# Will this change to a Trainium2 kernel pass its check?

The kernel runs 3 model parts in a row (persimmon, moonl, qwen317) on the 8 cores of one Trainium2 chip. It is written with Tile and Bass and kept as a source tree under src/, which a build step joins into one file. The check builds it, runs it in the instruction-level simulator with the race detector on, and compares the outputs with a reference. The source before the change passes.

## The change

~~~diff
--- a/src/common/places.py
+++ b/src/common/places.py
@@ -6,7 +6,7 @@
     "ident": _const(0, 256), "mask": _const(256, 256), "ones": _const(512, 256), "pick": _const(768, 32),
     "first_rows": _const(8096, 4096),
     "vec": _const(800, 480), "eps": (32 / 1024, 1280 / 1024, 1312 / 1024), "own16": _const(1344, 32), "own": _const(1376, 192),
-    "source": _const(9248, 96), "vec_rows": _const(1632, 256), "vec_raw": _const(1888, 32), "vec_down": _const(1920, 64), "same32": _const(9344, 256), "pick_i": _const(2848, 1152),
+    "source": _const(9248, 96), "vec_rows": _const(1632, 256), "vec_raw": _const(1888, 32), "vec_down": _const(1920, 64), "pick_i": _const(2848, 1152),
     "stats": (160 / 1024, *((2144 + 160 * i) / 1024 for i in range(4))),
     "rows": _const(4000, 4096),
     "x_own": _const(8096, 4096),
@@ -49,7 +49,7 @@
     "k_past": (4, A + 10, W + 106.5, W + 84, W + 110.5), "v_past": (16, W),
     "q_kT": (8, W + 16, A + 24), "q_w_qkv": (16, W + 60), "q_w_o": (8, W + 76),
     "q_x_own": (0.75, A + 9.25), "q_mine": (1 / 32, A + 9), "q_xT_own": (0.375, W + 119), "q_xT": _const(4000, 3072), "q_yT": (0.375, W + 119.5),
-    "q_sqT": (3, W + 121), "q_h": (1, W + 31), "q_hi": (1, W + 32), "q_lo": (1, W + 33), "q_part": (1, W + 35), "q_arrived": (8, W + 36), "q_y2": (1, W + 44), "q_one": (0.125, W + 45),
+    "q_sqT": (3, W + 121), "q_h": (4, W + 31), "q_part": (1, W + 35), "q_arrived": (8, W + 36), "q_y2": (1, W + 44), "q_one": (0.125, W + 45),
     "q_qk": (1, W + 45.125), "q_u": (1, W + 46.125), "q_t": (1, W + 28), "q_sq2": (1, W + 29), "q_qkv": (0.75, W + 30),
     "q_qm": (1, A + 10), "q_p": (1, A + 11), "q_pT": (1, A + 12), "q_dot": (0.5, A + 13), "q_fresh": (0.0625, A + 13.5),
     "q_mix": (0.1875, A + 13.625),
--- a/src/qwen317/heads.py
+++ b/src/qwen317/heads.py
@@ -3,18 +3,9 @@
 from src.common.types import ACT, ALU, BF, F32
 from src.qwen317 import config as c
 def project(ctx, plan):
-    plan.four = Banks(ctx, "q_qkv", [5]).next([c.ROWS, 4 * c.HEAD], F32)
+    ps = Banks(ctx, "q_qkv", [5]).next([c.ROWS, 4, c.HEAD], F32)
     for k in range(c.KT):
-        g = k % c.GROUPS
-        ctx.nc.tensor.matmul(plan.four[32 * g : 32 * g + 32, :], plan.h[:, k, :], plan.w_qkv[:, k, :], start=k < c.GROUPS,
-                             stop=k >= c.KT - c.GROUPS)
-def add_groups(ctx, plan):
-    nc, hi, lo = ctx.nc, *(ctx.tile(name, [c.ROWS, 4 * c.HEAD], BF) for name in ("q_hi", "q_lo"))
-    nc.scalar.copy(hi[:], plan.four[:])
-    nc.vector.tensor_tensor(lo[:], plan.four[:], hi[:], ALU.subtract)
-    ps = Banks(ctx, "q_qkv", [7]).next([c.ROWS, 4, c.HEAD], F32)
-    for n, half in enumerate((hi, lo)):
-        nc.tensor.matmul(ps[:].rearrange("p a c -> p (a c)"), plan.same[:], half[:], start=n == 0, stop=n == 1)
+        ctx.nc.tensor.matmul(ps[:], plan.h[:, k, :], plan.w_qkv[:, k, :], start=k == 0, stop=k == c.KT - 1)
     return ps
 def norm_and_turn(ctx, plan, ps):
     nc, one = ctx.nc, plan.one
--- a/src/qwen317/loads.py
+++ b/src/qwen317/loads.py
@@ -15,9 +15,11 @@
     ctx.stream.rows(plan.w_o, ctx.ins["qwen317_w_o"], order="(k p) c -> p k c")
 def cache(ctx, name):
     return ctx.ins[f"qwen317_{name}_past"].rearrange("b h (p s) e -> p b (h s) e", s=c.ST)
-def values(ctx, plan):
-    plan.v_past = ctx.tile("v_past", [P, c.BATCH, c.ST, c.HEAD], BF)
-    ctx.stream.load(plan.v_past, *((plan.v_past[:, b : b + 8], cache(ctx, "v")[:, b : b + 8]) for b in (0, 8)))
+def values(ctx, plan, half):
+    if half == 0:
+        plan.v_past = ctx.tile("v_past", [P, c.BATCH, c.ST, c.HEAD], BF)
+    some = slice(8 * half, 8 * half + 8)
+    ctx.stream.load(plan.v_past, (plan.v_past[:, some], cache(ctx, "v")[:, some]))
 def keys(ctx, quarter):
     k_past = ctx.tile("k_past", [P, 4, c.ST, c.HEAD], BF)
     ctx.stream.load(k_past, (k_past[:], cache(ctx, "k")[:, 4 * quarter : 4 * quarter + 4]))
@@ -48,10 +50,6 @@
     by_four = plan.own_row[:].rearrange("p (d e f) -> p d e f", d=2, f=4)
     for n in range(c.GROUPS):
         where(by_four[:, :, :, n], [[-16, 2], [-4, 4]], -33 * n, 1, ALU.not_equal, 1.0)
-    plan.same = ctx.tile("same32", [P, P], BF)
-    g.memset(plan.same[:], 0.0)
-    for n in range(1 - c.GROUPS, c.GROUPS):
-        where(plan.same[:], [[-1, P]], 32 * n, 1, ALU.not_equal, 1.0)
     g.memset(plan.head[:], 0.0)
     for n in range(c.ROWS // 16):
         block = ctx.tile("head_block", [P, 1], F32)
--- a/src/qwen317/take.py
+++ b/src/qwen317/take.py
@@ -27,12 +27,12 @@
     for r in range(CORES):
         nc.tensor.matmul(ps[:], ctx.const.ident[:], plan.xT[:, r, :], start=r == 0, stop=r == CORES - 1)
     y = ctx.tile("q_yT", [P, n], BF)
-    plan.h, plan.squares = ctx.tile("q_h", [P, c.KT, c.PAIR], BF), ctx.tile("q_sqT", [P, BLOCKS, c.ROWS], BF)
+    plan.h, plan.squares = ctx.tile("q_h", [P, c.KT, c.ROWS], BF), ctx.tile("q_sqT", [P, BLOCKS, c.ROWS], BF)
     by_block, times = (lambda tile: tile[:].rearrange("p (k b) -> p k b", b=c.BATCH)), c.ROWS // c.BATCH
     for k in range(c.KT):
         if k == 4:
             nc.vector.tensor_copy(y[:], ps[:])
-        values = by_block(ps if k < 4 else y)[:, k % BLOCKS, :].unsqueeze(1).broadcast_to([P, c.HEADS_A_KEY, c.BATCH])
+        values = by_block(ps if k < 4 else y)[:, k % BLOCKS, :].unsqueeze(1).broadcast_to([P, times, c.BATCH])
         nc.vector.tensor_scalar_mul(plan.h[:, k, :].rearrange("p (r b) -> p r b", b=c.BATCH), values, ctx.const.col("qwen317_g_a", k))
     nc.scalar.activation(plan.squares[:].rearrange("p k (r b) -> p k r b", b=c.BATCH),
                          by_block(y).unsqueeze(2).broadcast_to([P, BLOCKS, times, c.BATCH]), ACT.Square)
--- a/src/schedule.py
+++ b/src/schedule.py
@@ -90,8 +90,7 @@
     output.store(plan.hg_arrived)
     ctx.stage()
     q_loads.weights(ctx, after, "kv")
-    q_loads.values(ctx, after)
-    q_loads.output(ctx, after)
+    q_loads.values(ctx, after, 0)
     m_up.run(ctx, plan)
     ctx.stage()
 def moonl_ends_and_qwen(ctx, before, plan):
@@ -99,13 +98,16 @@
     m_down.begin(ctx, before)
     with ctx.tc.manual_schedule(engines=ENGINES):
         take.part(ctx, plan, before.hid_last, before.w_down)
+        ctx.stream.hold(plan.arrived)
+        q_loads.values(ctx, plan, 1)
+        q_loads.output(ctx, plan)
         out.prepare(ctx, plan)
         m_down.tile(ctx, before, 0)
         m_down.tile(ctx, before, 1)
         take.total(ctx, plan)
-        q_heads.project(ctx, plan)
+        ps = q_heads.project(ctx, plan)
         take.norm(ctx, plan)
-        q_heads.norm_and_turn(ctx, plan, q_heads.add_groups(ctx, plan))
+        q_heads.norm_and_turn(ctx, plan, ps)
         m_down.send(ctx, before, "m_down", (0, 1), ctx.trigger)
         m_down.tile(ctx, before, 4)
         m_down.send(ctx, before, "m_down_2", (4,))
@@ -118,8 +120,9 @@
         q_attention.softmax(ctx, plan, s)
         m_down.tile(ctx, before, 3, ("act",))
         m_down.send(ctx, before, "m_down_3", (2, 3))
-        m_down.collect(ctx, before, (4,))()
+        add = m_down.collect(ctx, before, (4,))
         q_attention.mix(ctx, plan)
+        add()
         out.begin(ctx, plan, before.y)
         out.send(ctx, plan, before.y)
         m_down.collect(ctx, before, (2, 3))()
~~~

## Review

The diff moves the load of the second half of v_past and that of w_o behind ctx.stream.hold(plan.arrived), and moves m_down.collect's closure past q_attention.mix. Where are hold, collect, values, output, add_groups, plan.four and plan.same defined and used in src/?

~~~text
$ grep -rnE 'def hold|\.hold\(|def collect|collect\(|values\(ctx|q_loads\.|add_groups|plan\.four|plan\.same|same32|v_past|w_o\b|c\.PAIR|HEADS_A_KEY' src
src/qwen317/config.py:1:BATCH, WIDTH, HEAD, PAST, HEADS_A_KEY = 16, 2048, 128, 512, 2
src/qwen317/config.py:8:PAIR = HEADS_A_KEY * BATCH
src/qwen317/config.py:14:    "qwen317_k_past": (None, EIGHT, None, None), "qwen317_v_past": (None, EIGHT, None, None), "qwen317_w_o": (EIGHT, None),
src/qwen317/attention.py:9:    plan.qm, dot = ctx.tile("q_qm", [P, c.BATCH, c.PAIR], BF), ctx.tile("q_dot", [c.ROWS, c.HEAD], F32)
src/qwen317/attention.py:10:    nc.vector.tensor_tensor(plan.qm[:], ps[:, : c.PAIR].unsqueeze(1).broadcast_to([P, c.BATCH, c.PAIR]), plan.of_batch[:], ALU.mult)
src/qwen317/attention.py:22:    plan.p, plan.fresh = ctx.tile("q_p", [c.ROWS, c.PAST], BF), ctx.tile("q_fresh", [c.ROWS, c.PAIR], BF)
src/qwen317/attention.py:45:                nc.tensor.matmul(out[:, :, b], plan.v_past[:, b, k, :], by_head[:, k, b % c.GROUPS, :, b], start=False,
src/qwen317/loads.py:14:    plan.w_o = ctx.tile("q_w_o", [P, c.HEADS_A_KEY, c.WIDTH], BF)
src/qwen317/loads.py:15:    ctx.stream.rows(plan.w_o, ctx.ins["qwen317_w_o"], order="(k p) c -> p k c")
src/qwen317/loads.py:18:def values(ctx, plan):
src/qwen317/loads.py:19:    plan.v_past = ctx.tile("v_past", [P, c.BATCH, c.ST, c.HEAD], BF)
src/qwen317/loads.py:20:    ctx.stream.load(plan.v_past, *((plan.v_past[:, b : b + 8], cache(ctx, "v")[:, b : b + 8]) for b in (0, 8)))
src/qwen317/loads.py:37:    plan.of_batch, plan.source = ctx.tile("of_batch", [P, c.BATCH, c.PAIR], BF), ctx.tile("source", [P, 3 * OWN], BF)
src/qwen317/loads.py:38:    plan.own_row, plan.head = ctx.tile("own_row", [P, c.PAIR], BF), ctx.tile("head", [P, 2], F32)
src/qwen317/loads.py:42:    for d in range(c.HEADS_A_KEY):
src/qwen317/loads.py:51:    plan.same = ctx.tile("same32", [P, P], BF)
src/qwen317/loads.py:52:    g.memset(plan.same[:], 0.0)
src/qwen317/loads.py:54:        where(plan.same[:], [[-1, P]], 32 * n, 1, ALU.not_equal, 1.0)
src/qwen317/take.py:30:    plan.h, plan.squares = ctx.tile("q_h", [P, c.KT, c.PAIR], BF), ctx.tile("q_sqT", [P, BLOCKS, c.ROWS], BF)
src/qwen317/take.py:35:        values = by_block(ps if k < 4 else y)[:, k % BLOCKS, :].unsqueeze(1).broadcast_to([P, c.HEADS_A_KEY, c.BATCH])
src/qwen317/heads.py:6:    plan.four = Banks(ctx, "q_qkv", [5]).next([c.ROWS, 4 * c.HEAD], F32)
src/qwen317/heads.py:9:        ctx.nc.tensor.matmul(plan.four[32 * g : 32 * g + 32, :], plan.h[:, k, :], plan.w_qkv[:, k, :], start=k < c.GROUPS,
src/qwen317/heads.py:11:def add_groups(ctx, plan):
src/qwen317/heads.py:13:    nc.scalar.copy(hi[:], plan.four[:])
src/qwen317/heads.py:14:    nc.vector.tensor_tensor(lo[:], plan.four[:], hi[:], ALU.subtract)
src/qwen317/heads.py:17:        nc.tensor.matmul(ps[:].rearrange("p a c -> p (a c)"), plan.same[:], half[:], start=n == 0, stop=n == 1)
src/qwen317/out.py:23:            nc.tensor.matmul(ps[32 * a : 32 * a + 32, :], plan.mix[:, at : at + 32], plan.w_o[:, d, lo : lo + HALF],
src/moonl/down.py:32:def collect(ctx, plan, tiles):
src/moonl/query.py:25:    plan.rotT = ctx.tile("m_rotT", [P, c.TILES, c.PAIRS, 16], BF)
src/moonl/query.py:26:    ps = Banks(ctx, "m_rotT", [3]).next([P, c.PAIRS, n], BF)
src/moonl/query.py:27:    for a in range(c.PAIRS):
src/moonl/query.py:32:    plan.qL, ring = ctx.tile("m_qL", [P, c.LT, c.TILES, 2, c.PAIRS, 16], BF), Banks(ctx, "m_qL", [0, 1, 2, 4, 5])
src/moonl/query.py:35:            ps = ring.next([P, c.PAIRS, n], F32)
src/moonl/query.py:36:            for a in range(c.PAIRS):
src/moonl/plan.py:3:        self.w_o = []
src/moonl/attention.py:26:        out = ps_m.next([P, 2, c.PAIRS, 16], F32)
src/moonl/attention.py:32:    plan.mixL = ctx.tile("m_mixL", [P, c.LT, 2, c.PAIRS, c.MY_TOKENS], BF)
src/moonl/loads.py:16:    tile = ctx.tile("m_w_o", [P, c.KT, 512], BF)
src/moonl/loads.py:17:    ctx.stream.rows(tile, ctx.ins["moonl_w_o"][:, 512 * a : 512 * a + 512], order="(k p) c -> p k c")
src/moonl/loads.py:18:    plan.w_o.append(tile)
(75 lines in all)
~~~

The grep gave collect at src/moonl/down.py:32 and values at src/qwen317/loads.py:18, but its 40-line limit cut off hold. The schedule hunk of the diff moves loads and the add. In which order do the stages of src/schedule.py stand around them?

~~~text
$ cat -n src/schedule.py | sed -n '66,145p'
66	    with ctx.tc.manual_schedule(engines={mybir.EngineType.PE}):
67	        query.run(ctx, plan, lambda: latent.turn_all(ctx, plan))
68	        finish_before()
69	    output = exchange.Publish(ctx, "0", 0, plan.y0, [(0, p.TILES)])
70	    output.send()
71	    ctx.stream.hold(plan.lat_arrived)
72	    keys = [q_loads.keys(ctx, quarter) for quarter in range(4)]
73	    m_loads.gate_up(ctx, plan)
74	    m_loads.down(ctx, plan)
75	    q_loads.weights(ctx, after, "q")
76	    m_attention.run(ctx, plan)
77	    m_attention.lift(ctx, plan)
78	    ctx.stage()
79	    m_oproj.run(ctx, plan)
80	    ctx.stage()
81	    ring = Banks(ctx, "kT", [2, 3])
82	    for quarter in range(4):
83	        q_loads.turn_keys(ctx, after, quarter, keys[quarter], ring)
84	        if quarter == 0:
85	            m_oproj.residual(ctx, plan)
86	    ctx.stage()
87	    take.prepare(ctx, after, plan.x3_hi, plan.x3_lo)
88	    ctx.stage()
89	    ctx.stream.hold(plan.hg_arrived)
90	    output.store(plan.hg_arrived)
91	    ctx.stage()
92	    q_loads.weights(ctx, after, "kv")
93	    q_loads.values(ctx, after)
94	    q_loads.output(ctx, after)
95	    m_up.run(ctx, plan)
96	    ctx.stage()
97	def moonl_ends_and_qwen(ctx, before, plan):
98	    ctx.const.log_and_exp(ctx)
99	    m_down.begin(ctx, before)
100	    with ctx.tc.manual_schedule(engines=ENGINES):
101	        take.part(ctx, plan, before.hid_last, before.w_down)
102	        out.prepare(ctx, plan)
103	        m_down.tile(ctx, before, 0)
104	        m_down.tile(ctx, before, 1)
105	        take.total(ctx, plan)
106	        q_heads.project(ctx, plan)
107	        take.norm(ctx, plan)
108	        q_heads.norm_and_turn(ctx, plan, q_heads.add_groups(ctx, plan))
109	        m_down.send(ctx, before, "m_down", (0, 1), ctx.trigger)
110	        m_down.tile(ctx, before, 4)
111	        m_down.send(ctx, before, "m_down_2", (4,))
112	        q_attention.queries(ctx, plan)
113	        m_down.collect(ctx, before, (0, 1))()
114	        exchange.publish(ctx, "1_a", 1, before.y, [(0, 2)])
115	        ctx.stage()
116	        m_down.tile(ctx, before, 2, ("act",))
117	        s = q_attention.scores(ctx, plan)
118	        q_attention.softmax(ctx, plan, s)
119	        m_down.tile(ctx, before, 3, ("act",))
120	        m_down.send(ctx, before, "m_down_3", (2, 3))
121	        m_down.collect(ctx, before, (4,))()
122	        q_attention.mix(ctx, plan)
123	        out.begin(ctx, plan, before.y)
124	        out.send(ctx, plan, before.y)
125	        m_down.collect(ctx, before, (2, 3))()
126	        exchange.publish(ctx, "1_b", 1, before.y, [(2, 4)], direct=True)
127	        warm.pe(ctx, 4, before.w_down[:, 0, :512], 2)
128	        out.store(ctx, plan)
129	def run(ctx):
130	    first, second = Persimmon(), Moonl()
131	    finish, third = persimmon(ctx, first, second)
132	    moonl(ctx, second, third, finish)
133	    moonl_ends_and_qwen(ctx, second, third)
~~~

The earlier grep gave collect at src/moonl/down.py:32, whose returned closure the diff now calls after q_attention.mix. Which tiles, banks, semaphores and engines do collect and its closure take?

~~~text
$ cat -n src/moonl/down.py | sed -n '1,60p'
1	from src.common import order, sums
2	from src.common.arena import Banks
3	from src.common.exchange import Exchange
4	from src.common.pipeline import Pipeline
5	from src.common.types import ALU, BF, F32, OWN, P
6	from src.moonl import config as c
7	def begin(ctx, plan):
8	    plan.arrived = {i: ctx.tile("m_arrived", [P, c.WIDTH], BF) for i in range(c.TILES)}
9	    plan.y, plan.parts = ctx.tile("m_y1", [c.MY_TOKENS, c.WIDTH], BF), {}
10	    plan.pipe, plan.ring, plan.sums = Pipeline(ctx, "m_down"), Banks(ctx, "m_down", (0, 2, 3)), Banks(ctx, "m_sum", [6, 7, 1])
11	def tile(ctx, plan, i, engines=("act", "dve")):
12	    nc, part = ctx.nc, ctx.tile("m_part", [P, c.WIDTH], BF)
13	    banks = [plan.ring.next([P, 512], F32) for _ in range(c.WIDTH // 512)]
14	    with plan.pipe.section() as s:
15	        for a, y in enumerate(banks):
16	            cols = slice(512 * a, 512 * a + 512)
17	            for k in range(c.HT):
18	                last = nc.tensor.matmul(y[:], plan.hid[:, k, i].rearrange("p r j -> p (r j)"), plan.w_down[:, k, cols],
19	                                        start=k == 0, stop=k == c.HT - 1)
20	            engine = engines[(a + i) % len(engines)]
21	            s.wait(engine, "full", s.add("full", last))
22	            s.add(engine, nc.scalar.mul(part[:, cols], y[:], 0.5) if engine == "act" else nc.vector.tensor_scalar_mul(part[:, cols], y[:], 0.5))
23	        s.finish([plan.hid, plan.w_down], "full")
24	        s.finish([part, *banks], "act", "dve")
25	    plan.parts[i] = part
26	def send(ctx, plan, stream, tiles, behind=None):
27	    with Exchange(ctx, [plan.arrived[i][:] for i in tiles], stream) as ex:
28	        for i in tiles:
29	            ex.scatter(plan.arrived[i][:], plan.parts[i][:], "R (S j) f -> S (R j) f", j=OWN)
30	            if behind is not None:
31	                order.behind(ctx, ex.trigger, behind, "the decode layer's rows go first")
32	def collect(ctx, plan, tiles):
33	    n, lo, hi = c.MY_TOKENS, 32 * (OWN * min(tiles) // 32), OWN * (max(tiles) + 1)
34	    ys = [plan.sums.next([n, 512], F32) for _ in range(c.WIDTH // 512)]
35	    for a, y in enumerate(ys):
36	        sums.groups(ctx, y, lambda i: plan.arrived[i][:, 512 * a : 512 * a + 512], tiles, False)
37	    def add():
38	        for a, y in enumerate(ys):
39	            cols = slice(512 * a, 512 * a + 512)
40	            ctx.nc.vector.tensor_tensor(plan.y[lo:hi, cols], y[lo:hi, :], plan.x3[lo:hi, cols], ALU.add)
41	    return add
~~~

The schedule shows both calls in moonl_ends_and_qwen, and down.py:34 takes y tiles from the ring on banks 6, 7 and 1 (line 10), added later by the closure at lines 37 to 40. What does Banks in src/common/arena.py, imported at down.py:2, do when bank or tile space is taken again?

~~~text
$ cat -n src/common/arena.py | sed -n '1,75p'
1	from contextlib import ExitStack
2	from src.common.places import PLACES, SBUF_KB
3	KB = 1024
4	BANK = 2 * KB
5	SIZE = {"bfloat16": 2, "float32": 4}
6	class Arena:
7	    def __init__(self, tc):
8	        self.stack, self.count, self.turns = ExitStack(), 0, {}
9	        self.sb = self.stack.enter_context(tc.sbuf_pool(name="arena", bufs=1))
10	        self.ps = self.stack.enter_context(tc.psum_pool(name="banks", bufs=1))
11	    def _tag(self, name):
12	        self.count += 1
13	        return f"{name}_{self.count}"
14	    def tile(self, name, shape, dtype):
15	        size, *slots = PLACES[name]
16	        turn = self.turns[name] = self.turns.get(name, -1) + 1
17	        offset, need = int(slots[turn % len(slots)] * KB), SIZE[dtype.name]
18	        for n in shape[1:]:
19	            need *= n
20	        assert need <= size * KB and offset + need <= SBUF_KB * KB and offset % 32 == 0, (name, need, size, offset)
21	        return self.sb.tile(shape, dtype, name=name, tag=self._tag(name), offset=offset)
22	    def bank(self, name, shape, dtype, bank):
23	        return self.ps.tile(shape, dtype, name=name, tag=self._tag(name), offset=bank * BANK)
24	    def close(self):
25	        self.stack.close()
26	class Banks:
27	    def __init__(self, ctx, name, banks):
28	        self.mem, self.name, self.banks, self.turn = ctx.mem, name, list(banks), 0
29	    def next(self, shape, dtype):
30	        bank = self.banks[self.turn % len(self.banks)]
31	        self.turn += 1
32	        return self.mem.bank(self.name, shape, dtype, bank)
~~~

Lines 32 to 41 of src/moonl/down.py show y tiles left live until the closure, which the diff runs after q_attention.mix. Which PSUM banks and engines do scores, softmax and mix in src/qwen317/attention.py use?

~~~text
$ cat -n src/qwen317/attention.py | sed -n '1,60p'
1	from src.common import evac
2	from src.common.arena import Banks
3	from src.common.types import ACT, ALU, AX, BF, F32, P
4	from src.qwen317 import config as c
5	def queries(ctx, plan):
6	    nc, one = ctx.nc, plan.one
7	    ps = Banks(ctx, "q_qT", [5]).next([P, c.ROWS], BF)
8	    nc.tensor.transpose(ps[:], plan.qkv[:, 0, :], ctx.const.ident[:])
9	    plan.qm, dot = ctx.tile("q_qm", [P, c.BATCH, c.PAIR], BF), ctx.tile("q_dot", [c.ROWS, c.HEAD], F32)
10	    nc.vector.tensor_tensor(plan.qm[:], ps[:, : c.PAIR].unsqueeze(1).broadcast_to([P, c.BATCH, c.PAIR]), plan.of_batch[:], ALU.mult)
11	    nc.vector.tensor_tensor(dot[:], plan.qkv[:, 0, :], plan.qkv[:, 1, :], ALU.mult)
12	    nc.vector.reduce_sum(one[:, 12:13], dot[:], axis=AX.X)
13	def scores(ctx, plan):
14	    s = Banks(ctx, "q_s", [4]).next([c.ROWS, c.PAST], F32)
15	    for b in range(c.BATCH):
16	        g = b % c.GROUPS
17	        ctx.nc.tensor.matmul(s[32 * g : 32 * g + 32, :], plan.qm[:, b, :], plan.kT[b // 8][:, b % 8, :], start=b < c.GROUPS,
18	                             stop=b >= c.BATCH - c.GROUPS)
19	    return s
20	def softmax(ctx, plan, s):
21	    nc, one = ctx.nc, plan.one
22	    plan.p, plan.fresh = ctx.tile("q_p", [c.ROWS, c.PAST], BF), ctx.tile("q_fresh", [c.ROWS, c.PAIR], BF)
23	    nc.vector.reduce_max(one[:, 13:14], s[:], axis=AX.X)
24	    nc.vector.tensor_scalar(one[:, 14:15], one[:, 13:14], one[:, 12:13], -1.0, ALU.max, ALU.mult)
25	    nc.scalar.activation(plan.p[:], s[:], ACT.Exp, bias=one[:, 14:15], scale=1.0, accum_out=one[:, 15:16])
26	    nc.scalar.activation(one[:, 16:17], one[:, 12:13], ACT.Exp, bias=one[:, 14:15], scale=1.0)
27	    nc.vector.tensor_tensor(one[:, 17:18], one[:, 15:16], one[:, 16:17], ALU.add)
28	    nc.vector.reciprocal(one[:, 18:19], one[:, 17:18])
29	    nc.vector.tensor_scalar_mul(plan.p[:], plan.p[:], one[:, 18:19])
30	    nc.vector.tensor_scalar(plan.fresh[:], plan.own_row[:], one[:, 16:17], one[:, 18:19], ALU.mult, ALU.mult)
31	def mix(ctx, plan):
32	    nc = ctx.nc
33	    ring, pT = Banks(ctx, "q_pT", [4, 1]), ctx.tile("q_pT", [P, c.ST, c.ROWS], BF)
34	    for k, on in ((0, "act"), (2, "dve")):
35	        ps = ring.next([P, 2, c.ROWS], BF)
36	        for a in range(2):
37	            nc.tensor.transpose(ps[:, a, :], plan.p[:, 128 * (k + a) : 128 * (k + a) + 128], ctx.const.ident[:])
38	        evac.copy(ctx, pT[:, k : k + 2, :], ps[:], on=on)
39	    out = Banks(ctx, "q_mix", [5]).next([P, 2, c.BATCH], F32)
40	    nc.tensor.matmul(out[:].rearrange("p d b -> p (d b)"), plan.qkv[:, 2, :], plan.fresh[:], start=True, stop=False)
41	    by_head = pT[:].rearrange("p k (g d b) -> p k g d b", g=c.GROUPS, d=2)
42	    for ks in ((0, 1), (2, 3)):
43	        for b in range(c.BATCH):
44	            for k in ks:
45	                nc.tensor.matmul(out[:, :, b], plan.v_past[:, b, k, :], by_head[:, k, b % c.GROUPS, :, b], start=False,
46	                                 stop=b == c.BATCH - 1 and k == c.ST - 1)
47	    plan.mix = ctx.tile("q_mix", [P, 5 * c.BATCH], BF)
48	    nc.gpsimd.memset(plan.mix[:], 0.0)
49	    evac.copy(ctx, plan.mix[:, 16:80].rearrange("p (d z b) -> p d z b", d=2, b=c.BATCH)[:, :, 0, :], out[:], on="act")
~~~

The places hunk of the diff widens q_h to four units at W + 31 and removes q_hi, q_lo and same32. Which other tiles are placed in those units and around q_h in src/common/places.py?

~~~text
$ cat -n src/common/places.py | sed -n '1,80p'
1	SBUF_KB = 207.5
2	W, A = 16.5, 145.0
3	def _const(byte, size):
4	    return (size / 1024, byte / 1024)
5	CONST = {
6	    "ident": _const(0, 256), "mask": _const(256, 256), "ones": _const(512, 256), "pick": _const(768, 32),
7	    "first_rows": _const(8096, 4096),
8	    "vec": _const(800, 480), "eps": (32 / 1024, 1280 / 1024, 1312 / 1024), "own16": _const(1344, 32), "own": _const(1376, 192),
9	    "source": _const(9248, 96), "vec_rows": _const(1632, 256), "vec_raw": _const(1888, 32), "vec_down": _const(1920, 64), "same32": _const(9344, 256), "pick_i": _const(2848, 1152),
10	    "stats": (160 / 1024, *((2144 + 160 * i) / 1024 for i in range(4))),
11	    "rows": _const(4000, 4096),
12	    "x_own": _const(8096, 4096),
13	    "q_raw": _const(8096, 1024), "own_row": _const(9120, 64), "head": _const(9184, 32), "head_block": _const(9216, 32),
14	    "table": _const(12192, 3072), "swing": _const(15264, 1536),
15	    "m_turn_k": _const(12192, 512), "m_turn_q": _const(12704, 512), "m_cs": _const(13216, 256),
16	    "q_table": _const(13472, 2048), "of_batch": _const(15520, 1024),
17	}
18	PERSIMMON = {
19	    "w_qk_in": (4, *(W + 24 + 4 * n for n in range(4))), "w_v_in": (4, W + 40, W + 44), "w_qkv": (24, W),
20	    "w_o": (16, *(W + 24 + 16 * a for a in range(4))),
21	    "w_up": (16, *(W + 88.5 + 16 * m for m in range(2))),
22	    "w_down": (8, W, W + 8, W + 16, W + 120.5),
23	    "h": (24, A), "b_qkv": (1.5, A + 59.5), "bias": (1.5, W + 124.5), "moments": (1 / 32, 1568 / 1024, 1600 / 1024, 2784 / 1024, 2816 / 1024), "b_col": (1, A + 57),
24	    "x_half": (2, W + 88.5, W + 90.5), "x": (4, *(W + 92.5 + 4 * i for i in range(5))), "n1": (4, *(W + 112.5 + 4 * i for i in range(3))),
25	    "qT": (6, A + 24), "kT": (3, A + 30), "v": (3, A + 33), "sq": (2, A + 36), "qn": (2, A + 38, A + 40), "turned": (1, A + 42, A + 43),
26	    "tmp": (2, A + 44), "p": (1.5, A + 47, A + 48.5, A + 50), "pT": (1.5, A + 51.5, A + 53, A + 54.5),
27	    "one": (1 / 32, *(A + 56 + i / 32 for i in range(15))), "mix_out": (3, A + 56.5), "mix_in": (3, A + 59.5),
28	    "cs": (0.375, A + 46), "gain_swap": (0.125, A + 46.375), "gains": (0.25, A + 46.5), "gain_row": (0.25, A + 46.75),
29	    "shift": (1 / 32, A + 56.5 - 1 / 32), "minus_mean": (1 / 32, A + 46.75), "unit": (0.1875, A + 46.5), "shift_row": (0.75, W + 126.5),
30	    "sq2": (3, A + 51), "x1_hi": (3, A + 56.5), "x1_lo": (3, A + 32), "mean2": (0.375, A + 45), "root2": (0.375, A + 45.375),
31	    "x1": (8, A + 24), "h2": (3, A + 36), "h2_all": (9, A, A + 3, A + 9, A + 15),
32	    "hid": (12, A + 39), "relu": (1.5, A + 51, A + 52.5, A + 54), "y0": (4, A + 51),
33	    "part": (6, A + 56, A + 32), "arrived": (6, *(A + 6 * a for a in range(4))),
34	}
35	MOONL = {
36	    "m_w_q": (54, W + 24), "m_w_kv": (10.5, W + 78),
37	    "m_w_lift": (18, W + 88.5), "m_w_kT": (9, W + 106.5),
38	    "m_w_o": (12, W, W + 12, A + 39),
39	    "m_w_gu": (24, W + 24), "m_w_down": (12, W + 48),
40	    "m_n1": (3, W + 115.5), "m_h": (2, W + 118.5), "m_lat_own": (1, W + 120.5), "m_lat": (5, A), "m_latT": (5, A + 5),
41	    "m_qT": (2, A + 10), "m_rot": (1.5, A + 12), "m_t1": (3, A + 13.5), "m_t2": (3, W + 121.5), "m_rotT": (1, W + 124.5),
42	    "m_qL": (5.75, A + 32), "m_p": (1.25, A + 56, A + 57.25, A + 58.5), "m_pT": (2, A + 18, A + 20), "m_mixL": (5.75, A + 24),
43	    "m_mixT": (2, A + 30), "m_one": (1 / 32, *(A + 55 + i / 32 for i in range(16))), "m_sq": (1, A + 38),
44	    "m_x3": (6, A + 32), "m_h3": (2, A), "m_sqT": (2, A + 2), "m_x3_hi": (2, A + 4), "m_x3_lo": (2, A + 6), "m_root": (0.5, A + 8), "m_h3_all": (7.5, W + 88.5, W + 91, W + 96),
45	    "m_hid": (5, A + 44), "m_hid_last": (0.125, A + 8.5), "m_th": (1.25, A + 10, A + 11.25), "m_gate": (1.25, A + 12.5, A + 13.75),
46	    "m_part": (3, W + 103.5, W + 88.5, A + 55, A + 58, W + 91.5), "m_arrived": (3, A, A + 3, A + 6, A + 16, A + 19), "m_y1": (3, W + 116),
47	}
48	QWEN = {
49	    "k_past": (4, A + 10, W + 106.5, W + 84, W + 110.5), "v_past": (16, W),
50	    "q_kT": (8, W + 16, A + 24), "q_w_qkv": (16, W + 60), "q_w_o": (8, W + 76),
51	    "q_x_own": (0.75, A + 9.25), "q_mine": (1 / 32, A + 9), "q_xT_own": (0.375, W + 119), "q_xT": _const(4000, 3072), "q_yT": (0.375, W + 119.5),
52	    "q_sqT": (3, W + 121), "q_h": (1, W + 31), "q_hi": (1, W + 32), "q_lo": (1, W + 33), "q_part": (1, W + 35), "q_arrived": (8, W + 36), "q_y2": (1, W + 44), "q_one": (0.125, W + 45),
53	    "q_qk": (1, W + 45.125), "q_u": (1, W + 46.125), "q_t": (1, W + 28), "q_sq2": (1, W + 29), "q_qkv": (0.75, W + 30),
54	    "q_qm": (1, A + 10), "q_p": (1, A + 11), "q_pT": (1, A + 12), "q_dot": (0.5, A + 13), "q_fresh": (0.0625, A + 13.5),
55	    "q_mix": (0.1875, A + 13.625),
56	}
57	PLACES = CONST | PERSIMMON | MOONL | QWEN
~~~

The lines answer the bank question: q_pT in attention.py:33 uses banks 4 and 1, m_sum uses 6, 7 and 1, while arena.py:23 only passes a fixed offset. m_sum y in bank 1 would still await its add on DVE. What does Tile do when a tile is placed on a live one, and is an error or a wait produced?

~~~text
$ grep -rnE '[Rr]elease|deadlock|overlap|stale|already freed' docs
(library or docs, not printed)
~~~

The question of what hold does is still open, since the first grep cut off its definition, and the diff adds ctx.stream.hold(plan.arrived). Where are hold, load, rows, the moonl width, ENGINES and the qwen arrived tile defined?

~~~text
$ grep -rnE 'def hold|def load|def rows|\.hold\(|plan\.arrived|WIDTH, |WIDTH =|def groups|ENGINES =|ROWS.* = |KT.* = |def copy|"q_arrived"|"q_part"' src
src/qwen317/config.py:1:BATCH, WIDTH, HEAD, PAST, HEADS_A_KEY = 16, 2048, 128, 512, 2
src/qwen317/config.py:5:KT = WIDTH // 128
src/qwen317/config.py:9:ROWS = GROUPS * PAIR
src/qwen317/take.py:16:    ps, count = Banks(ctx, "q_part", [1]).next([P, BLOCKS, c.BATCH], F32), hid.shape[1]
src/qwen317/take.py:23:    plan.arrived = exchange.gather(ctx, "take", plan.xT[:], own[:].rearrange("p k b -> p (k b)"))
src/qwen317/out.py:10:    plan.parts = ctx.tile("q_arrived", [P, CORES, HALF], BF)
src/qwen317/out.py:25:    plan.part = ctx.tile("q_part", [P, HALF], BF)
src/moonl/down.py:8:    plan.arrived = {i: ctx.tile("m_arrived", [P, c.WIDTH], BF) for i in range(c.TILES)}
src/moonl/down.py:27:    with Exchange(ctx, [plan.arrived[i][:] for i in tiles], stream) as ex:
src/moonl/down.py:29:            ex.scatter(plan.arrived[i][:], plan.parts[i][:], "R (S j) f -> S (R j) f", j=OWN)
src/moonl/down.py:36:        sums.groups(ctx, y, lambda i: plan.arrived[i][:, 512 * a : 512 * a + 512], tiles, False)
src/moonl/config.py:2:TOKENS, WIDTH, HEADS, NOPE, ROT, LAT, HIDDEN = 640, 1536, 12, 128, 64, 384, 4096
src/moonl/config.py:7:KT = WIDTH // 128
src/moonl/config.py:11:ROWS = PAIRS * OWN
src/schedule.py:40:    ctx.stream.hold(plan.hg_arrived)
src/schedule.py:51:def load_ahead(ctx, before, plan, a):
src/schedule.py:53:        ctx.stream.hold(before.sent[a])
src/schedule.py:71:    ctx.stream.hold(plan.lat_arrived)
src/schedule.py:89:    ctx.stream.hold(plan.hg_arrived)
src/common/sums.py:1:def groups(ctx, y, arrived, tiles, begun):
src/common/stream.py:9:    def hold(self, wait):
src/common/stream.py:11:    def load(self, tile, *pieces):
src/common/stream.py:19:    def rows(self, tile, weight, step=None, order="(p k) c -> p k c", view=None):
src/common/evac.py:2:def copy(ctx, out, in_, scale=None, on=None):
src/common/consts.py:4:ROWS = [("persimmon_g_a", 16), ("persimmon_b_a", 16)]
src/common/consts.py:48:    def load_later(self, ctx):
src/common/places.py:52:    "q_sqT": (3, W + 121), "q_h": (1, W + 31), "q_hi": (1, W + 32), "q_lo": (1, W + 33), "q_part": (1, W + 35), "q_arrived": (8, W + 36), "q_y2": (1, W + 44), "q_one": (0.125, W + 45),
src/common/types.py:7:ENGINES = {mybir.EngineType.PE, mybir.EngineType.Activation, mybir.EngineType.DVE}
src/common/softmax.py:9:def rows(ctx, p, s, one):
src/persimmon/down.py:25:    sums.groups(ctx, y, lambda i: plan.arrived[a][:, i, :], range(c.TILES), False)
src/persimmon/down.py:28:    plan.sent, plan.arrived = [], [ctx.tile("arrived", [P, c.TILES, 512], BF) for _ in range(CHUNKS)]
src/persimmon/down.py:35:    with Exchange(ctx, [t[:] for t in plan.arrived], "down") as ex, ctx.tc.manual_schedule(engines=ENGINES):
src/persimmon/down.py:42:            plan.sent.append(ex.scatter(plan.arrived[a][:], part[:], "R (S j) i f -> S (R j) i f", j=OWN))
src/persimmon/config.py:2:TOKENS, WIDTH, HEADS, HEAD, HIDDEN = 768, 2048, 32, 64, 8192
src/persimmon/config.py:7:KT = WIDTH // 128
src/persimmon/ln2.py:42:        nc.vector.scalar_tensor_tensor(root[:], sums[1][:], 1.0 / c.WIDTH, root[:], ALU.mult, ALU.subtract)
src/persimmon/heads.py:7:def load_rows(ctx, plan):
src/persimmon/ln1.py:17:def rows(ctx, plan, i, m, on="dve"):
src/build.py:158:def load(name):
~~~

Moonl WIDTH is 1536, so each m_sum collect takes three tiles of 512 columns, on banks 6, 7 and 1, and m_sum in bank 1 is live at mix. The docs lines did not show what Tile does there. Which library text defines a tile placed by offset over a live one?

~~~text
$ grep -rnE 'offset.*(overlap|wait|release|live)|(overlap|wait|release|live).*offset|[Dd]eadlock|released tile|after.*release|def _?release' lib/concourse/tile.py
(library or docs, not printed)
~~~

The grep pointed to line 93 of lib/concourse/tile.py, which names a deadlock. Does the text around it cover a tile put on a live one?

~~~text
$ cat -n lib/concourse/tile.py | sed -n '70,135p'
(library or docs, not printed)
~~~

The second grep gave hold at src/common/stream.py:9 and q_pT's copy at evac.py:2. What text do hold, load and rows of the stream hold, as the diff puts hold(plan.arrived) ahead of the second half of v_past and of w_o?

~~~text
$ grep -rnE . src/common/stream.py
1:from concourse import mybir
2:from src.common.types import P
3:RING = 10
4:_SYNC = mybir.DependencyInfo(mybir.DependencyClass.Sync, mybir.DependencyReason.DATA)
5:class Stream:
6:    def __init__(self, ctx):
7:        self.ctx, self.behind, self.count = ctx, None, 0
8:        self.ring = [ctx.tc.alloc_semaphore(f"stream_{n}") for n in range(RING)]
9:    def hold(self, wait):
10:        self.behind = wait
11:    def load(self, tile, *pieces):
12:        tc, sem = self.ctx.tc, self.ring[self.count % RING]
13:        self.count += 1
14:        with tc.tile_critical(name=f"load_{self.count}", done={(sem, 16 * len(pieces)): [tile]}) as section:
15:            for out, in_ in pieces:
16:                self.ctx.nc.sync.dma_start(out=out, in_=in_).then_inc(sem, 16)
17:        if self.behind is not None:
18:            tc.add_manual_dep(section, self.behind.ins.name, _SYNC, reason="the exchange has the DMA engines")
19:    def rows(self, tile, weight, step=None, order="(p k) c -> p k c", view=None):
20:        source, view = weight.rearrange(order, p=P), tile if view is None else view
21:        count = source.shape[1]
22:        step = step or count
23:        self.load(tile, *((view[:, k : k + step, :], source[:, k : k + step, :]) for k in range(0, count, step)))
24:def small(ctx, out, in_, queue="scalar"):
25:    return getattr(ctx.nc, queue).dma_start(out=out, in_=in_)
~~~

Which lines under lib/concourse say what a pool tile with an offset does to overlapping earlier tiles?

~~~text
$ grep -rnE '(offset|overlap).*(tile|bytes).*(wait|release|user|earlier|last)|(wait|release).*(overlap|offset)|later tile|earlier tile' lib/concourse
(library or docs, not printed)
~~~

The last grep gave one line, lib/concourse/tile_autobufs_cs.py:54; it did not settle how an offset tile is placed on a live one. Stream.load adds a dependency on the held instruction. Decisive lines are attention.py:33-38 against down.py:10 and 34-40. Does the check find the bank 1 cycle of PE and DVE?

## Verdict

1. The change puts add(), the closure of collect(..., (4,)), after mix in a block whose PE, Activation and DVE orders are manual (types.py:7, schedule.py:100).
2. Moonl WIDTH is 1536, so down.py:34 takes 3 tiles per collect from banks 6, 7, 1 (line 10); the third lies in bank 1. Its reader is the DVE add, down.py:40.
3. mix takes q_pT from banks 4, 1 (attention.py:33). The k = 2 turn writes bank 1 by PE transposes (37) and names "dve" for its copy (34, 38).
4. Before, the adds were issued before mix, so bank 1 was read before it was taken. Now the transposes likely wait for release of m_sum's bank 1, hence for the add; the add stands behind the copy on DVE; the copy waits for the transposes. This cycle weighs most. Arena passes a fixed offset (arena.py:23); Tile's rule for such a tile was not read, so a bad read remains the lesser alternative.
5. q_h: 16 x 128 x 2 = 4096 bytes, fitting 4 KB from W + 31 to W + 35, where q_part begins (places.py:52). q_hi and q_lo are removed. Other overlaps there, such as m_w_gu at W + 24, were not followed to their last reader: open.
6. Loads: stream.py:17-18 adds a dependency on plan.arrived, set at take.py:23. Exchange waits, the half loads of v_past and their semaphore counts were not worked through: open, weighed lower.
7. project sums all k in one PSUM tile in bank 5; same32 goes with its reader at heads.py:17. Result: deadlock.

Forecast: deadlock.

## The check

~~~text
tile_stack_persimmon_moonl_qwen317.py: 46 modules, 1832 lines
E   concourse.bass_interp.DeadlockException: Deadlock detected!
E   Tile q_pT_5033 (needed by I-5034, InstMatmult from src/qwen317/attention.py:37) is waiting for a slot of tag 'q_pT_592' of pool 'banks' (bufs=1); live tiles on the bytes of that tag's free slots: m_sum_5024.
E   If tiles on the same bytes must be live at the same time, give one of them other bytes, for example with offset= or a larger ring window.
Core 0 deadlocked waiting for tile slot q_pT_5033 (space=PSUM, bytes=262144, tag=Some("q_pT_592_banks_98")) in I-5034
(cores stuck: [0]; every core's waits and its program are in check.log)
1 failed
~~~

## Finding the cause

The check answered the question: q_pT_5033 waits in PE's I-5034, attention.py:37, for a slot on whose bytes m_sum_5024 is live. A cure would give q_pT another bank than 1. Which banks do all the PSUM users in src/ take?

~~~text
$ grep -rnE 'Banks\(|\.bank\(' src
src/qwen317/attention.py:7:    ps = Banks(ctx, "q_qT", [5]).next([P, c.ROWS], BF)
src/qwen317/attention.py:14:    s = Banks(ctx, "q_s", [4]).next([c.ROWS, c.PAST], F32)
src/qwen317/attention.py:33:    ring, pT = Banks(ctx, "q_pT", [4, 1]), ctx.tile("q_pT", [P, c.ST, c.ROWS], BF)
src/qwen317/attention.py:39:    out = Banks(ctx, "q_mix", [5]).next([P, 2, c.BATCH], F32)
src/qwen317/take.py:8:    nc, mine = ctx.nc, ctx.mem.bank("q_mine", [P, 1], F32, 1)
src/qwen317/take.py:16:    ps, count = Banks(ctx, "q_part", [1]).next([P, BLOCKS, c.BATCH], F32), hid.shape[1]
src/qwen317/take.py:26:    ps = Banks(ctx, "q_x", [4]).next([P, n], F32)
src/qwen317/take.py:40:    nc, sums = ctx.nc, Banks(ctx, "q_ss", [6]).next([c.ROWS, 1], F32)
src/qwen317/heads.py:6:    ps = Banks(ctx, "q_qkv", [5]).next([c.ROWS, 4, c.HEAD], F32)
src/qwen317/out.py:13:    plan.part_ps = Banks(ctx, "q_o", [3]).next([P, HALF], F32)
src/qwen317/out.py:30:    y = Banks(ctx, "q_y2", [0]).next([P, HALF], F32)
src/moonl/latent.py:22:    turn.with_gain(ctx, Banks(ctx, "m_turn", [6, 7]), plan.n1, lambda k: plan.h[:, k, :], "moonl_g_a")
src/moonl/latent.py:25:    ps = Banks(ctx, "m_kv", [0]).next([n, c.LAT + c.ROT], F32)
src/moonl/latent.py:39:    plan.latT, ring = ctx.tile("m_latT", [P, c.LT + 1, c.TOKENS], BF), Banks(ctx, "m_latT", [6, 7])
src/moonl/down.py:10:    plan.pipe, plan.ring, plan.sums = Pipeline(ctx, "m_down"), Banks(ctx, "m_down", (0, 2, 3)), Banks(ctx, "m_sum", [6, 7, 1])
src/moonl/query.py:7:    plan.qT, ring = ctx.tile("m_qT", [P, c.HEADS, n], BF), Banks(ctx, "m_q", [4, 5])
src/moonl/query.py:16:    rot, ring = ctx.tile("m_rot", [n, c.HEADS, c.ROT], BF), Banks(ctx, "m_rot", [1, 2])
src/moonl/query.py:26:    ps = Banks(ctx, "m_rotT", [3]).next([P, c.PAIRS, n], BF)
src/moonl/query.py:32:    plan.qL, ring = ctx.tile("m_qL", [P, c.LT, c.TILES, 2, c.PAIRS, 16], BF), Banks(ctx, "m_qL", [0, 1, 2, 4, 5])
src/moonl/up.py:10:    ring = Banks(ctx, "m_gu", range(2, 2 + RING))
src/moonl/attention.py:33:    one_bank, two_banks = Banks(ctx, "m_s", [0, 1, 2, 3]), Banks(ctx, "m_s2", [0, 2])
src/moonl/attention.py:34:    ps_t, ps_m, waiting, pTs = Banks(ctx, "m_pT", [4, 5]), Banks(ctx, "m_mix", [6, 7]), [], {}
src/moonl/attention.py:65:    plan.mixT, ring = ctx.tile("m_mixT", [P, c.HEADS, n], BF), Banks(ctx, "m_lift", [0, 2])
src/moonl/loads.py:42:    plan.w_kT, ring = ctx.tile("m_w_kT", [P, c.HEADS, c.LAT], BF), Banks(ctx, "m_kT", [7, 6])
src/moonl/oproj.py:9:    nc, n, y = ctx.nc, c.MY_TOKENS, ctx.mem.bank("m_x3T", [P, STEP, c.MY_TOKENS], F32, 4 + b)
src/moonl/oproj.py:21:    total, root = ctx.mem.bank("m_ss", [P, n], F32, 1), ctx.tile("m_root", [P, n], F32)
src/moonl/oproj.py:50:    plan.x3, ring = ctx.tile("m_x3", [n, c.WIDTH], F32), Banks(ctx, "m_x3", [0, 1])
src/schedule.py:81:    ring = Banks(ctx, "kT", [2, 3])
src/common/warm.py:5:    ps = Banks(ctx, "warm", [bank]).next([P, 512], F32)
src/common/arena.py:32:        return self.mem.bank(self.name, shape, dtype, bank)
src/common/consts.py:57:        turned = ctx.mem.bank("vecT", [P, count + DOWN[1]], BF, 7)
src/persimmon/down.py:30:    pipe, ring, banks = Pipeline(ctx, "down"), Banks(ctx, "down", range(6)), Banks(ctx, "sum", [6])
src/persimmon/start.py:8:    nc, ring = ctx.nc, Banks(ctx, "ln1", [4, 5])
src/persimmon/start.py:9:    ps_qk, ps_v = Banks(ctx, "qk", [0, 2]), Banks(ctx, "v", [1, 3])
src/persimmon/start.py:72:    qkv.transpose(ctx, plan, 0, turned[0], Banks(ctx, "turn", [7]))
src/persimmon/ln2.py:14:    sums = [ctx.mem.bank("sum2", [P, n], F32, BANKS + k) for k in range(2)]
src/persimmon/ln2.py:31:            oproj.bank(ctx, plan, b)
src/persimmon/ln2.py:54:    nc, n, ring = ctx.nc, c.MY_TOKENS, Banks(ctx, "x1", [6, 7, 4, 5])
src/persimmon/up.py:10:    ring = Banks(ctx, "up", range(RING))
src/persimmon/attention.py:33:    ps_qk, ps_v, ps_t, ps_m = (Banks(ctx, name, [bank]) for name, bank in (("qk", 0), ("v", 1), ("turn", 6), ("mix", 7)))
(47 lines in all)
~~~

The check's message names the q_pT and m_sum tiles. begin and send of src/qwen317/out.py are called after mix, prepare before it. Which tiles do prepare, begin and send there keep live around the moved add?

~~~text
$ cat -n src/qwen317/out.py | sed -n '1,60p'
1	from src.common import exchange
2	from src.common.arena import Banks
3	from src.common.types import BF, CORES, F32, P
4	from src.qwen317 import config as c
5	from src.qwen317.take import OWN
6	HALF = 256
7	def _quarters():
8	    return [(a, half, slice(16 - 16 * half, 48 - 16 * half)) for half in range(2) for a in range(4)]
9	def prepare(ctx, plan):
10	    plan.parts = ctx.tile("q_arrived", [P, CORES, HALF], BF)
11	    ctx.nc.vector.memset(plan.parts[:], 0.0)
12	def begin(ctx, plan, y1):
13	    plan.part_ps = Banks(ctx, "q_o", [3]).next([P, HALF], F32)
14	    for a, half, window in _quarters():
15	        lo = (512 * a + HALF * half) % c.BEFORE
16	        ctx.nc.tensor.matmul(plan.part_ps[32 * a : 32 * a + 32, :], plan.source[OWN, window], y1[OWN, lo : lo + HALF],
17	                             start=half == 0, stop=False)
18	def send(ctx, plan, y1):
19	    nc, ps = ctx.nc, plan.part_ps
20	    for d in range(2):
21	        for a, half, window in _quarters():
22	            lo, at = 512 * a + HALF * half, window.start + 32 * d
23	            nc.tensor.matmul(ps[32 * a : 32 * a + 32, :], plan.mix[:, at : at + 32], plan.w_o[:, d, lo : lo + HALF],
24	                             start=False, stop=d == 1 and half == 1)
25	    plan.part = ctx.tile("q_part", [P, HALF], BF)
26	    nc.scalar.copy(plan.part[:], ps[:])
27	    exchange.publish(ctx, "1_c", 1, y1, [(4, 5)], direct=True, wholes=[plan.parts[:]], pieces=[(lambda rank: plan.parts[:, rank, :], plan.part[:])])
28	def store(ctx, plan):
29	    nc = ctx.nc
30	    y = Banks(ctx, "q_y2", [0]).next([P, HALF], F32)
31	    for r in range(CORES):
32	        nc.tensor.matmul(y[:], ctx.const.ident[:], plan.parts[:, r, :] if r else plan.part[:], start=r == 0, stop=r == CORES - 1)
33	    y2 = ctx.tile("q_y2", [P, HALF], BF)
34	    nc.vector.tensor_copy(y2[:], y[:])
35	    nc.gpsimd.dma_start(out=ctx.outs[2].rearrange("b (k c) -> k b c", c=HALF), in_=y2[:])
~~~

The stalled kernel lets the stream loads go behind plan.arrived. take.py:16 and 23 were shown by grep. What do part, total and norm in src/qwen317/take.py place and wait for?

~~~text
$ cat -n src/qwen317/take.py | sed -n '1,60p'
1	from src.common import exchange
2	from src.common.arena import Banks
3	from src.common.types import ACT, ALU, BF, CORES, F32, P
4	from src.qwen317 import config as c
5	OWN = slice(64, 80)
6	BLOCKS = c.BEFORE // 128
7	def prepare(ctx, plan, hi, lo):
8	    nc, mine = ctx.nc, ctx.mem.bank("q_mine", [P, 1], F32, 1)
9	    nc.tensor.matmul(mine[:], ctx.const.ones[OWN, :], plan.source[OWN, 16:17], start=True, stop=True)
10	    factor, plan.residual = ctx.tile("q_mine", [P, 1], F32), ctx.tile("q_x_own", [P, BLOCKS, c.BATCH], F32)
11	    nc.vector.tensor_copy(factor[:], mine[:])
12	    nc.vector.tensor_tensor(plan.residual[:], hi[:, :, OWN], lo[:, :, OWN], ALU.add)
13	    nc.vector.tensor_scalar_mul(plan.residual[:], plan.residual[:], factor[:])
14	def part(ctx, plan, hid, w_down):
15	    nc = ctx.nc
16	    ps, count = Banks(ctx, "q_part", [1]).next([P, BLOCKS, c.BATCH], F32), hid.shape[1]
17	    for b in range(BLOCKS):
18	        cols = slice(128 * b, 128 * b + 128)
19	        for k in range(count):
20	            nc.tensor.matmul(ps[:, b, :], w_down[:, k, cols], hid[:, k, :], start=k == 0, stop=k == count - 1)
21	    own, plan.xT = ctx.tile("q_xT_own", [P, BLOCKS, c.BATCH], BF), ctx.tile("q_xT", [P, CORES, BLOCKS * c.BATCH], BF)
22	    nc.vector.scalar_tensor_tensor(own[:], ps[:], 0.5, plan.residual[:], ALU.mult, ALU.add)
23	    plan.arrived = exchange.gather(ctx, "take", plan.xT[:], own[:].rearrange("p k b -> p (k b)"))
24	def total(ctx, plan):
25	    nc, n = ctx.nc, BLOCKS * c.BATCH
26	    ps = Banks(ctx, "q_x", [4]).next([P, n], F32)
27	    for r in range(CORES):
28	        nc.tensor.matmul(ps[:], ctx.const.ident[:], plan.xT[:, r, :], start=r == 0, stop=r == CORES - 1)
29	    y = ctx.tile("q_yT", [P, n], BF)
30	    plan.h, plan.squares = ctx.tile("q_h", [P, c.KT, c.ROWS], BF), ctx.tile("q_sqT", [P, BLOCKS, c.ROWS], BF)
31	    by_block, times = (lambda tile: tile[:].rearrange("p (k b) -> p k b", b=c.BATCH)), c.ROWS // c.BATCH
32	    for k in range(c.KT):
33	        if k == 4:
34	            nc.vector.tensor_copy(y[:], ps[:])
35	        values = by_block(ps if k < 4 else y)[:, k % BLOCKS, :].unsqueeze(1).broadcast_to([P, times, c.BATCH])
36	        nc.vector.tensor_scalar_mul(plan.h[:, k, :].rearrange("p (r b) -> p r b", b=c.BATCH), values, ctx.const.col("qwen317_g_a", k))
37	    nc.scalar.activation(plan.squares[:].rearrange("p k (r b) -> p k r b", b=c.BATCH),
38	                         by_block(y).unsqueeze(2).broadcast_to([P, BLOCKS, times, c.BATCH]), ACT.Square)
39	def norm(ctx, plan):
40	    nc, sums = ctx.nc, Banks(ctx, "q_ss", [6]).next([c.ROWS, 1], F32)
41	    one = plan.one = ctx.tile("q_one", [c.ROWS, 32], F32)
42	    for k in range(c.KT):
43	        nc.tensor.matmul(sums[:], plan.squares[:, k % BLOCKS, :], ctx.const.ones[:, 0:1], start=k == 0, stop=k == c.KT - 1)
44	    nc.scalar.activation(one[:, 2:3], sums[:], ACT.Ln, bias=ctx.const.eps[c.EPS][:], scale=1.0 / c.WIDTH)
45	    nc.scalar.activation(one[:, 0:1], one[:, 2:3], ACT.Exp, scale=-0.5)
46	    nc.scalar.activation(one[:, 1:2], one[:, 2:3], ACT.Exp, scale=-1.0)
~~~

out.py:13 takes bank 3 and out.py:30 bank 0 after m_down's ring of 0, 2 and 3, and the add stays before out.begin, which reads y1. A bank of that ring is a candidate for q_pT. How does Pipeline, imported at down.py:4, end a section and free its banks?

~~~text
$ grep -rnE . src/common/pipeline.py
1:ENGINE = {"act": "scalar", "dve": "vector"}
2:class Pipeline:
3:    def __init__(self, ctx, name, counters=("full", "act", "dve")):
4:        self.ctx, self.name, self.sections = ctx, name, 0
5:        self.sem = {c: ctx.tc.alloc_semaphore(f"{name}_{c}") for c in counters}
6:    def section(self):
7:        self.sections += 1
8:        return Section(self)
9:class Section:
10:    def __init__(self, pipe):
11:        self.nc, self.sem, self.done = pipe.ctx.nc, pipe.sem, {}
12:        self.count = dict.fromkeys(pipe.sem, 0)
13:        self.guard = pipe.ctx.tc.tile_critical(name=f"{pipe.name}_{pipe.sections}", done=self.done)
14:    def __enter__(self):
15:        self.guard.__enter__()
16:        return self
17:    def __exit__(self, *error):
18:        return self.guard.__exit__(*error)
19:    def add(self, counter, instruction):
20:        instruction.then_inc(self.sem[counter], 1)
21:        self.count[counter] += 1
22:        return self.count[counter]
23:    def wait(self, engine, counter, count):
24:        if count > 0:
25:            getattr(self.nc, ENGINE.get(engine, engine)).wait_ge(self.sem[counter], count)
26:    def finish(self, tiles, *counters):
27:        for c in counters:
28:            if self.count[c]:
29:                self.done.setdefault((self.sem[c], self.count[c]), []).extend(tiles)
~~~

pipeline.py:26-29 answered the question: finish ties a section's part and bank tiles to the act and dve counts, so bank 0 comes free once tile 3's copies are done, ahead of mix. Does the changed kernel pass when q_pT takes bank 0 in place of bank 1?

The message names q_pT_5033, needed by the transpose at src/qwen317/attention.py:37, and the live tile m_sum_5024 on its bytes. q_pT takes banks 4 and 1 (attention.py:33). collect(..., (4,)) places three m_sum tiles in banks 6, 7 and 1 (down.py:10, 34). The change stores the closure in add and calls it after mix, so the DVE add at down.py:40, last reader of that collect's tile in bank 1, follows DVE's copy of the second q_pT (attention.py:38). That copy needs the transposes, which need bank 1 free. schedule.py's moved add() set the cycle off. m_down's tile 3 leaves bank 0 before mix in program order, and q_y2 takes it only in out.store, so q_pT can use it.

~~~diff
--- a/src/qwen317/attention.py
+++ b/src/qwen317/attention.py
@@ -30,7 +30,7 @@
     nc.vector.tensor_scalar(plan.fresh[:], plan.own_row[:], one[:, 16:17], one[:, 18:19], ALU.mult, ALU.mult)
 def mix(ctx, plan):
     nc = ctx.nc
-    ring, pT = Banks(ctx, "q_pT", [4, 1]), ctx.tile("q_pT", [P, c.ST, c.ROWS], BF)
+    ring, pT = Banks(ctx, "q_pT", [4, 0]), ctx.tile("q_pT", [P, c.ST, c.ROWS], BF)
     for k, on in ((0, "act"), (2, "dve")):
         ps = ring.next([P, 2, c.ROWS], BF)
         for a in range(2):
~~~

The build likely no longer finds the cycle, since bank 0 is released by tile 3's copies, which stand ahead of mix. The kernel then likely passes; the less certain part is the held v_past and w_o loads, whose order was not followed to its end.

~~~text
tile_stack_persimmon_moonl_qwen317.py: 46 modules, 1832 lines
Relative error of output 0 in the simulator: 4.107e-03
Relative error of output 1 in the simulator: 5.480e-03
Relative error of output 2 in the simulator: 5.848e-03
1 passed
~~~

## Why

The change calls add(), the closure of collect(..., (4,)), after q_attention.mix in src/schedule.py, in a block that keeps PE, Activation and DVE in written order. That add on DVE (src/moonl/down.py:40) is the last reader of the collect's m_sum tile in bank 1. In mix, the second q_pT tile also takes bank 1 (src/qwen317/attention.py:33), and its DVE copy (line 38) stands ahead of the add. So the transposes at line 37 wait for the bank, the add stands behind the copy, and the copy needs the transposes. The build deadlocked, naming q_pT_5033 and the live m_sum_5024. With q_pT in banks 4 and 0 and the rest of the change kept, the check passed.

Read before the verdict: src/schedule.py:66-145, src/moonl/down.py:1-60, src/common/arena.py:1-75, src/qwen317/attention.py:1-60, src/common/places.py:1-80, lib/concourse/tile.py:70-135.
